# Will this change to a Trainium2 kernel pass its check?

The kernel runs 3 model parts in a row (gemma1b, dsv2, olmo1) on the 8 cores of one Trainium2 chip. It is written with Tile and Bass and kept as a source tree under src/, which a build step joins into one file. The check builds it, runs it in the instruction-level simulator with the race detector on, and compares the outputs with a reference. The source before the change passes.

## The change

~~~diff
--- a/src/common/setup.py
+++ b/src/common/setup.py
@@ -1,7 +1,7 @@
 import numpy as np
 from concourse import bass, mybir
 from src.common.arena import BF16, F32, WEIGHT, half
-from src.common.consts import ALU, EPS, FAR, GAINS, LATER, ROWS
+from src.common.consts import ALU, FAR, GAINS, LATER, LOG_EXP, ROWS
 from src.common import tables
 I32 = mybir.dt.int32
 AT = WEIGHT + 138496
@@ -24,6 +24,7 @@
     return t
 def load_first(nc, ins, c, t):
     nc.scalar.dma_start(c.ident32[:], t.tables[:, 0:128])
+    nc.scalar.preload_act_table_set(LOG_EXP)
     for name, (first, rows, _, _) in GAINS.items():
         if first < LATER:
             nc.scalar.dma_start(t.grow[first : first + rows, :], ins[name].rearrange("(r d) -> r d", d=128))
@@ -55,14 +56,9 @@
             dve.up(nc.vector.tensor_scalar(c.gain[:, at : at + count], got[:, at - first : at - first + count], added, factor, ALU.add, ALU.mult))
 def fill_first(nc, lanes, arena, c, t):
     b = arena.banks
-    uses = [c.eps, c.ident, c.ones, c.ident32, c.gain, c.cos1, c.sin1, c.cosq, c.sinq, t.grow, t.own, t.query, b[0], b[2]]
+    uses = [c.ident, c.gain, c.cos1, c.sin1, c.cosq, c.sinq, t.grow, t.own, t.query, b[0], b[2]]
     with lanes.section("setup", uses) as s:
         pe, act, dve = s.pe, s.act, s.dve
-        nc.vector.memset(c.ones[:], 1.0)
-        for i, value in enumerate(EPS):
-            nc.vector.memset(c.eps[:, i : i + 1], value)
-        ident = dve.up(nc.vector.tensor_copy(c.ident[:], c.ident32[:]))
-        nc.tensor.wait_ge(dve.sem, ident)
         rows = pe.up(nc.tensor.transpose(half(b[0])[:, 0:LATER], t.grow[:LATER, :], c.ident[:LATER, :LATER]))
         for i in range(2):
             last = nc.tensor.transpose(half(b[2])[:, 64 * i : 64 * i + 48], t.own[:48, i, :], c.ident[:48, :48])
--- a/src/common/softmax.py
+++ b/src/common/softmax.py
@@ -1,15 +1,20 @@
 from src.common.consts import ACT, ALU
 LOW = -3.0e38
-def rows(nc, s, bank, mask, masked, p, normed, st, ready, scale=1.0):
+def exps(nc, s, groups, scale=1.0):
     act, dve = s.act, s.dve
-    nc.vector.wait_ge(s.pe.sem, ready)
-    top = dve.up(nc.vector.tensor_tensor_reduce(masked, bank, mask, 1.0, LOW, ALU.add, ALU.max, st[:, 0:1]))
-    nc.vector.wait_ge(dve.sem, top)
-    top = dve.up(nc.vector.tensor_scalar(st[:, 1:2], st[:, 0:1], -scale, None, ALU.mult))
-    nc.scalar.wait_ge(dve.sem, top)
-    got = act.up(nc.scalar.activation(p, masked, ACT.Exp, bias=st[:, 1:2], scale=scale, accum_out=st[:, 2:3]))
-    nc.vector.wait_ge(act.sem, got)
-    inv = dve.up(nc.vector.reciprocal(st[:, 3:4], st[:, 2:3]))
-    nc.vector.wait_ge(dve.sem, inv)
-    return dve.up(nc.vector.tensor_scalar(normed, p, st[:, 3:4], None, ALU.mult))
+    tops = []
+    for bank, mask, masked, _, st, ready in groups:
+        nc.vector.wait_ge(s.pe.sem, ready)
+        top = dve.up(nc.vector.tensor_tensor_reduce(masked, bank, mask, 1.0, LOW, ALU.add, ALU.max, st[:, 0:1]))
+        nc.vector.wait_ge(dve.sem, top)
+        tops.append(dve.up(nc.vector.tensor_scalar(st[:, 1:2], st[:, 0:1], -scale, None, ALU.mult)))
+    counts = []
+    for (_, _, masked, p, st, _), top in zip(groups, tops):
+        nc.scalar.wait_ge(dve.sem, top)
+        counts.append(act.up(nc.scalar.activation(p, masked, ACT.Exp, bias=st[:, 1:2], scale=scale)))
+    return counts
+def sums(nc, ones, bank, weights, tiles):
+    for k in range(tiles):
+        last = nc.tensor.matmul(bank, ones[:, :], weights(k), start=k == 0, stop=k == tiles - 1)
+    return last
 
--- a/src/dsv2/mix.py
+++ b/src/dsv2/mix.py
@@ -1,16 +1,24 @@
-from src.common import ffn
+from src.common import ffn, softmax
+from src.common.consts import ALU
 from src.dsv2.config import TILES
 def run(env, m):
-    nc, lanes, c, b = env.nc, env.lanes, env.c, env.banks
-    with lanes.section("dsv2.mix", [m.v, m.pt, m.mix, m.wo, m.part, *b[:6]]) as s:
+    nc, c, b = env.nc, env.c, env.banks
+    with env.lanes.section("dsv2.mix", [m.v, m.pt, m.inv, m.mix, m.wo, m.part, c.ones, *b[:7]]) as s:
         pe, dve = s.pe, s.dve
-        ready = []
+        for h in range(2):
+            total = softmax.sums(nc, c.ones, b[6][:, 256 * h : 256 * h + 256], lambda k: m.pt[:, h, k, :], 2)
+        total = pe.up(total)
         for h in range(2):
             for k in range(2):
                 last = nc.tensor.matmul(b[h][:, :256], m.v[:, k, 128 * h : 128 * h + 128], m.pt[:, h, k, :], start=k == 0, stop=k == 1)
-            full = pe.up(last)
-            nc.vector.wait_ge(pe.sem, full)
-            ready.append(dve.up(nc.vector.tensor_copy(m.mix[:, h, :], b[h][:, :256])))
+            pe.up(last)
+        nc.vector.wait_ge(pe.sem, total)
+        inv = dve.up(nc.vector.reciprocal(m.inv[:].rearrange("p h q -> p (h q)"), b[6][:, :]))
+        nc.vector.wait_ge(dve.sem, inv)
+        ready = []
+        for h in range(2):
+            nc.vector.wait_ge(pe.sem, total + 1 + h)
+            ready.append(dve.up(nc.vector.tensor_tensor(m.mix[:, h, :], b[h][:, :256], m.inv[:, h, :], ALU.mult)))
         ffn.lower(
             nc, s, b[2:6], range(TILES), 2,
             lambda n, k: m.wo[:, k, 128 * n : 128 * n + 128],
--- a/src/dsv2/plan.py
+++ b/src/dsv2/plan.py
@@ -28,8 +28,8 @@
     "t": (A + 47008, [128, 2, 256], F32),
     "sm": (W + 146688, [128, 4, 256], F32),
     "st": (A + 53888, [128, 16], F32),
-    "p": (W + 138496, [128, 4, 256], F32),
-    "pn": (W + 142592, [128, 4, 256], BF16),
+    "p": (W + 138496, [128, 4, 256], BF16),
+    "inv": (W + 140544, [128, 2, 256], F32),
     "pt": (W + 144640, [128, 2, 2, 256], BF16),
     "part": (A + 37088, [128, 8, 16, 32], BF16),
     "sums": (A + 22848, [128, 8, 16, 32], BF16),
--- a/src/dsv2/scores.py
+++ b/src/dsv2/scores.py
@@ -2,21 +2,22 @@
 from src.common.arena import half
 def run(env, m):
     nc, lanes, c, b = env.nc, env.lanes, env.c, env.banks
-    with lanes.section("dsv2.scores", [m.q, m.kn, m.kr, m.sm, m.p, m.pn, m.pt, m.st, c.mask2, c.ident, *b[:6]]) as s:
+    with lanes.section("dsv2.scores", [m.q, m.kn, m.kr, m.sm, m.p, m.pt, m.st, c.mask2, c.ident, *b[:6]]) as s:
         pe, act, dve = s.pe, s.act, s.dve
-        full = []
+        groups = []
         for i in range(4):
             h, q = i // 2, slice(128 * (i % 2), 128 * (i % 2) + 128)
             nc.tensor.matmul(b[i][:, :256], m.q[:, h, q], m.kn[:, h, :], start=True, stop=False)
-            full.append(pe.up(nc.tensor.matmul(b[i][:, :256], m.q[:, 2, q], m.kr[:, h, :], start=False, stop=True)))
+            full = pe.up(nc.tensor.matmul(b[i][:, :256], m.q[:, 2, q], m.kr[:, h, :], start=False, stop=True))
+            groups.append((b[i][:, :256], c.mask2[:, i % 2, :], m.sm[:, i, :], m.p[:, i, :], m.st[:, 2 * i : 2 * i + 2], full))
+        counts = softmax.exps(nc, s, groups)
         for i in range(4):
             h, at = i // 2, 128 * (i % 2)
-            done = softmax.rows(nc, s, b[i][:, :256], c.mask2[:, i % 2, :], m.sm[:, i, :], m.p[:, i, :], m.pn[:, i, :], m.st[:, 4 * i : 4 * i + 4], full[i])
-            nc.tensor.wait_ge(dve.sem, done)
+            nc.tensor.wait_ge(act.sem, counts[i])
             for k in range(2):
-                last = nc.tensor.transpose(half(b[4 + h])[:, 256 * k + at : 256 * k + at + 128], m.pn[:, i, 128 * k : 128 * k + 128], c.ident[:, :])
+                last = nc.tensor.transpose(half(b[4 + h])[:, 256 * k + at : 256 * k + at + 128], m.p[:, i, 128 * k : 128 * k + 128], c.ident[:, :])
             flipped = pe.up(last)
             if i % 2:
-                nc.scalar.wait_ge(pe.sem, flipped)
-                act.up(nc.scalar.copy(m.pt[:, h, :, :].rearrange("p k q -> p (k q)"), half(b[4 + h])[:, :512]))
+                nc.vector.wait_ge(pe.sem, flipped)
+                dve.up(nc.vector.tensor_copy(m.pt[:, h, :, :].rearrange("p k q -> p (k q)"), half(b[4 + h])[:, :512]))
 
--- a/src/gemma1b/entry.py
+++ b/src/gemma1b/entry.py
@@ -1,32 +1,43 @@
 from concourse import bass
 from src.common import norms
 from src.common.arena import half
-from src.common.consts import ALU, gain
+from src.common.consts import ALU, EPS, gain
 from src.gemma1b.config import OWN, TILES, TURN
 def load(nc, ins, m, pid):
     nc.sync.dma_start(m.xo[:OWN, :], ins["gemma1b_x"].rearrange("(j c) d -> c j d", c=8)[bass.ds(pid, 1), :, :].rearrange("o j d -> (o j) d"))
-def run(env, m):
+def root(env, m):
     nc, lanes, c, b = env.nc, env.lanes, env.c, env.banks
-    with lanes.section("gemma.entry", [m.xo, m.xt, m.sq, m.xg, m.rs, m.hmine, c.ident, c.ones, c.gain, c.eps, b[6], b[7]]) as s:
+    with lanes.section("gemma.root", [m.xo, m.xt, m.sq, m.rs, c.ident, c.ident32, c.ones, c.eps, b[6], b[7]]) as s:
         pe, act, dve = s.pe, s.act, s.dve
+        nc.vector.memset(c.ones[:], 1.0)
+        for i, value in enumerate(EPS):
+            nc.vector.memset(c.eps[:, i : i + 1], value)
+        ident = dve.up(nc.vector.tensor_copy(c.ident[:], c.ident32[:]))
+        nc.tensor.wait_ge(dve.sem, ident)
         for k in range(TILES):
             last = nc.tensor.transpose(half(b[6])[:, 48 * k : 48 * k + 48], m.xo[:OWN, 128 * k : 128 * k + 128], c.ident[:OWN, :OWN])
         own = pe.up(last)
-        nc.vector.wait_ge(pe.sem, own)
-        xt = dve.up(nc.vector.tensor_copy(m.xt[:].rearrange("p n t -> p (n t)"), half(b[6])[:, 0:432]))
-        nc.scalar.wait_ge(dve.sem, xt)
-        sq = act.up(norms.squares(nc, m.sq[:], m.xt[:]))
-        nc.vector.wait_ge(dve.sem, xt)
-        xg = dve.up(nc.vector.tensor_tensor(m.xg[:], m.xt[:], norms.over_tokens(gain(c, "gemma1b_g_a"), OWN), ALU.mult))
+        flat = lambda t: t[:].rearrange("p n t -> p (n t)")
+        nc.scalar.wait_ge(pe.sem, own)
+        sq = act.up(norms.squares(nc, flat(m.sq), half(b[6])[:, 0:432]))
+        nc.vector.wait_ge(act.sem, sq)
+        dve.up(nc.vector.tensor_copy(flat(m.xt), half(b[6])[:, 0:432]))
         nc.tensor.wait_ge(act.sem, sq)
         total = pe.up(norms.total(nc, c.ones, b[7][:, :OWN], lambda k: m.sq[:, k, :], TILES))
-        root = norms.root(nc, s, m.rs[:], b[7][:, :OWN], c.eps[:, 0:1], (pe, total))
-        nc.vector.wait_ge(act.sem, root)
+        norms.root(nc, s, m.rs[:], b[7][:, :OWN], c.eps[:, 0:1], (pe, total))
+def run(env, m):
+    nc, lanes, c = env.nc, env.lanes, env.c
+    with lanes.section("gemma.entry", [m.xt, m.xg, m.rs, m.hmine, c.gain]) as s:
+        dve = s.dve
+        xg = dve.up(nc.vector.tensor_tensor(m.xg[:], m.xt[:], norms.over_tokens(gain(c, "gemma1b_g_a"), OWN), ALU.mult))
         nc.vector.wait_ge(dve.sem, xg)
         halves = lambda ap: ap.rearrange("p n (s t) -> p s n t", s=2)
         for i in range(2):
             got = dve.up(nc.vector.tensor_tensor(m.hmine[:, i, :, :], halves(m.xg[:])[:, i, :, :], norms.over_tiles(m.rs[:, TURN * i : TURN * i + TURN], TILES), ALU.mult))
         nc.vector.wait_ge(dve.sem, got)
-        copies = m.hmine[:, 0:2, :, :].rearrange("p s n t -> p (s n t)").unsqueeze(1).to_broadcast([128, 3, 432])
-        dve.up(nc.vector.tensor_copy(m.hmine[:, 2:8, :, :].rearrange("p (r s) n t -> p r (s n t)", r=3), copies))
+        nc.scalar.wait_ge(dve.sem, got)
+        pair = lambda ap: ap.rearrange("p s n t -> p (s n t)")
+        copies = pair(m.hmine[:, 0:2, :, :]).unsqueeze(1).to_broadcast([128, 2, 432])
+        dve.up(nc.vector.tensor_copy(m.hmine[:, 2:6, :, :].rearrange("p (r s) n t -> p r (s n t)", r=2), copies))
+        s.act.up(nc.scalar.copy(pair(m.hmine[:, 6:8, :, :]), pair(m.hmine[:, 0:2, :, :])))
 
--- a/src/gemma1b/mix.py
+++ b/src/gemma1b/mix.py
@@ -1,15 +1,20 @@
-from src.common import ffn
+from src.common import ffn, softmax
+from src.common.consts import ALU
 from src.gemma1b.config import QUERIES as Q, TILES
 def run(env, m):
     nc, b = env.nc, env.banks
-    with env.lanes.section("gemma.mix", [m.v, m.pt, m.mix, m.wo, m.yhead, b[0], b[1], b[3], *b[4:8]]) as s:
+    with env.lanes.section("gemma.mix", [m.v, m.pt, m.inv, m.mix, m.wo, m.yhead, env.c.ones, *b]) as s:
         ready = []
+        total = s.pe.up(softmax.sums(nc, env.c.ones, b[2][:, :Q], lambda i: m.pt[:, i, :], 3))
+        nc.vector.wait_ge(s.pe.sem, total)
+        inv = s.dve.up(nc.vector.reciprocal(m.inv[:], b[2][:, :Q]))
         for part in range(2):
             for i in range(3):
                 last = nc.tensor.matmul(b[part][:, :Q], m.v[:, i, 128 * part : 128 * part + 128], m.pt[:, i, :], start=i == 0, stop=i == 2)
             full = s.pe.up(last)
             nc.vector.wait_ge(s.pe.sem, full)
-            ready.append(s.dve.up(nc.vector.tensor_copy(m.mix[:, part, :], b[part][:, :Q])))
+            nc.vector.wait_ge(s.dve.sem, inv)
+            ready.append(s.dve.up(nc.vector.tensor_tensor(m.mix[:, part, :], b[part][:, :Q], m.inv[:], ALU.mult)))
         ffn.lower(
             nc, s, b[3:8], range(TILES), 2,
             lambda n, k: m.wo[:, k, 128 * n : 128 * n + 128],
--- a/src/gemma1b/plan.py
+++ b/src/gemma1b/plan.py
@@ -26,8 +26,8 @@
     "qrs": (A + 19008, [128, 192], F32),
     "qt": (A + 19776, [128, 2, 192], BF16),
     "sm": (A + 20544, [128, 2, 384], F32),
-    "p": (A + 23616, [128, 2, 384], F32),
-    "pn": (A + 26688, [128, 2, 384], BF16),
+    "p": (A + 23616, [128, 2, 384], BF16),
+    "inv": (A + 25152, [128, 192], F32),
     "pt": (A + 28224, [128, 3, 192], BF16),
     "st": (A + 29376, [128, 16], F32),
     "mix": (A + 29440, [128, 2, 192], BF16),
--- a/src/gemma1b/scores.py
+++ b/src/gemma1b/scores.py
@@ -4,21 +4,15 @@
 ROWS = 2 * OWN
 def run(env, m):
     nc, lanes, c, b = env.nc, env.lanes, env.c, env.banks
-    uses = [m.qt, m.kvall, m.vt, m.v, m.sm, m.p, m.pn, m.pt, m.st, c.mask1, c.ident, *b[:5]]
+    uses = [m.qt, m.kvall, m.vt, m.v, m.sm, m.p, m.pt, m.st, c.mask1, c.ident, *b[:5]]
     with lanes.section("gemma.scores", uses) as s:
         pe, act, dve = s.pe, s.act, s.dve
         ready = []
+        packed = dve.up(nc.vector.tensor_copy(m.vt[:].rearrange("p n (c t) -> p c n t", c=8), m.kvall[:, :, 2:4, :]))
         for g in range(2):
             for part in range(2):
                 last = nc.tensor.matmul(b[g][:ROWS, :384], m.qt[:, part, ROWS * g : ROWS * g + ROWS], m.kvall[:, :, part, :], start=part == 0, stop=part == 1)
-                if g + part == 0:
-                    env.stream.tick()
             ready.append(pe.up(last))
-        packed = dve.up(nc.vector.tensor_copy(m.vt[:].rearrange("p n (c t) -> p c n t", c=8), m.kvall[:, :, 2:4, :]))
-        done = []
-        for g in range(2):
-            st = m.st[:ROWS, 4 * g : 4 * g + 4]
-            done.append(softmax.rows(nc, s, b[g][:ROWS, :384], c.mask1[:ROWS, g, :], m.sm[:ROWS, g, :], m.p[:ROWS, g, :], m.pn[:ROWS, g, :], st, ready[g]))
         nc.tensor.wait_ge(dve.sem, packed)
         for i in range(3):
             for part in range(2):
@@ -26,16 +20,13 @@
         values = pe.up(last)
         nc.scalar.wait_ge(pe.sem, values)
         act.up(nc.scalar.copy(m.v[:].rearrange("p i e -> p (i e)"), half(b[4])[:, :768]))
+        groups = [(b[g][:ROWS, :384], c.mask1[:ROWS, g, :], m.sm[:ROWS, g, :], m.p[:ROWS, g, :], m.st[:ROWS, 2 * g : 2 * g + 2], ready[g]) for g in range(2)]
+        counts = softmax.exps(nc, s, groups)
         for g in range(2):
-            nc.tensor.wait_ge(dve.sem, done[g])
+            nc.tensor.wait_ge(act.sem, counts[g])
             for i in range(3):
-                last = nc.tensor.transpose(half(b[2 + g])[:, ROWS * i : ROWS * i + ROWS], m.pn[:ROWS, g, 128 * i : 128 * i + 128], c.ident[:ROWS, :ROWS])
+                last = nc.tensor.transpose(half(b[2 + g])[:, ROWS * i : ROWS * i + ROWS], m.p[:ROWS, g, 128 * i : 128 * i + 128], c.ident[:ROWS, :ROWS])
             flipped = pe.up(last)
-            dst, src = m.pt[:, :, ROWS * g : ROWS * g + ROWS], half(b[2 + g])[:, 0 : 3 * ROWS].rearrange("p (i q) -> p i q", i=3)
-            if g:
-                nc.vector.wait_ge(pe.sem, flipped)
-                dve.up(nc.vector.tensor_copy(dst, src))
-            else:
-                nc.scalar.wait_ge(pe.sem, flipped)
-                act.up(nc.scalar.copy(dst, src))
+            nc.vector.wait_ge(pe.sem, flipped)
+            dve.up(nc.vector.tensor_copy(m.pt[:, :, ROWS * g : ROWS * g + ROWS], half(b[2 + g])[:, 0 : 3 * ROWS].rearrange("p (i q) -> p i q", i=3)))
 
--- a/src/olmo1/config.py
+++ b/src/olmo1/config.py
@@ -3,6 +3,7 @@
 PAIRS = HEADS * SEQS
 SCALE = 0.088388348
 def cached(pair):
-    h, seq = divmod(pair, SEQS)
-    return seq * HEADS + h
+    h, col = divmod(pair, SEQS)
+    core, token = divmod(col, OWN)
+    return (8 * token + core) * HEADS + h
 
--- a/src/olmo1/mix.py
+++ b/src/olmo1/mix.py
@@ -1,14 +1,22 @@
 from src.common.consts import ALU
 from src.olmo1.config import PAIRS, cached
 def run(env, m):
-    nc, lanes, c, b = env.nc, env.lanes, env.c, env.banks
-    with lanes.section("olmo.mix", [m.v, m.pt, m.vt, m.t, m.mix, b[4], b[5]]) as s:
+    nc, b = env.nc, env.banks
+    with env.lanes.section("olmo.mix", [m.v, m.pt, m.vt, m.t, m.inv, m.mix, b[4], b[5]]) as s:
         pe, dve = s.pe, s.dve
         for pair in range(PAIRS):
             last = nc.tensor.matmul(b[5][:, pair : pair + 1], m.v[:, cached(pair), :], m.pt[:, pair : pair + 1], start=True, stop=True)
         full = pe.up(last)
-        t = dve.up(nc.vector.tensor_tensor(m.t[:], m.vt[:], b[4][:, :PAIRS], ALU.mult))
+        new, past = b[4][:, :PAIRS], b[4][:, 128 : 128 + PAIRS]
+        t = dve.up(nc.vector.tensor_copy(m.inv[:], new))
         nc.vector.wait_ge(dve.sem, t)
+        t = dve.up(nc.vector.tensor_tensor(m.inv[:], m.inv[:], past, ALU.add))
+        fresh = dve.up(nc.vector.tensor_tensor(m.t[:], m.vt[:], new, ALU.mult))
+        nc.vector.wait_ge(dve.sem, t)
+        inv = dve.up(nc.vector.reciprocal(m.inv[:], m.inv[:]))
         nc.vector.wait_ge(pe.sem, full)
-        dve.up(nc.vector.tensor_tensor(m.mix[:].rearrange("p h t -> p (h t)"), b[5][:, :PAIRS], m.t[:], ALU.add))
+        nc.vector.wait_ge(dve.sem, max(fresh, inv))
+        t = dve.up(nc.vector.tensor_tensor(m.t[:], m.t[:], b[5][:, :PAIRS], ALU.add))
+        nc.vector.wait_ge(dve.sem, t)
+        dve.up(nc.vector.tensor_tensor(m.mix[:].rearrange("p h t -> p (h t)"), m.t[:], m.inv[:], ALU.mult))
 
--- a/src/olmo1/output.py
+++ b/src/olmo1/output.py
@@ -4,7 +4,7 @@
 def residual(env, m):
     nc, c, b = env.nc, env.c, env.banks
     with env.lanes.section("olmo.residual", [m.res, m.resp, m.x, c.ident, b[4]]) as s:
-        packed = s.dve.up(nc.vector.tensor_copy(m.resp[:].rearrange("p n (t r) -> p r n t", r=8), m.res[:]))
+        packed = s.dve.up(nc.vector.tensor_copy(m.resp[:].rearrange("p n (r t) -> p r n t", r=8), m.res[:]))
         nc.tensor.wait_ge(s.dve.sem, packed)
         for n in range(2):
             last = nc.tensor.transpose(half(b[4])[:SEQS, 128 * n : 128 * n + 128], m.resp[:, n, :], c.ident[:, :])
@@ -23,5 +23,7 @@
 def buffer(env):
     return env.nc.dram_tensor("y2_all", [8, SEQS, 256], BF16)
 def store(env, every, out):
-    env.nc.sync.dma_start(out.rearrange("b (r n) -> r b n", r=8), every[:, :, :])
+    rows = every.rearrange("r (c j) n -> r c j n", c=8)
+    for r in range(8):
+        env.nc.sync.dma_start(out.rearrange("(j c) (r n) -> r c j n", c=8, r=8)[r], rows[r])
 
--- a/src/olmo1/plan.py
+++ b/src/olmo1/plan.py
@@ -21,8 +21,8 @@
     "prod": (A + 16736, [128, 96], F32),
     "s": (A + 17120, [128, 96], F32),
     "st": (A + 17504, [128, 16], F32),
-    "p": (A + 17568, [128, 128], F32),
-    "pn": (A + 18080, [128, 128], BF16),
+    "p": (A + 17568, [128, 128], BF16),
+    "inv": (A + 17824, [128, 96], F32),
     "pt": (A + 18336, [128, 96], BF16),
     "new": (A + 18528, [128, 128], F32),
     "t": (A + 19040, [128, 96], F32),
--- a/src/olmo1/scores.py
+++ b/src/olmo1/scores.py
@@ -1,42 +1,37 @@
+from concourse import mybir
+from src.common.arena import half
 from src.common.consts import ACT, ALU
-from src.common.arena import half
 from src.olmo1.config import PAIRS, SCALE, cached
-from concourse import mybir
-def run(env, m):
-    nc, lanes, c, b = env.nc, env.lanes, env.c, env.banks
-    uses = [m.k, m.qr, m.s, m.st, m.p, m.pn, m.pt, m.new, c.ident, c.ident32, b[0], b[1], b[2], b[3], b[4]]
-    with lanes.section("olmo.scores", uses) as s:
-        pe, act, dve = s.pe, s.act, s.dve
+def products(env, m):
+    nc, c, b = env.nc, env.c, env.banks
+    with env.lanes.section("olmo.products", [m.k, m.qr, m.s, c.ident32, b[0], b[1]]) as s:
         for pair in range(PAIRS):
             last = nc.tensor.matmul(b[0][:, pair : pair + 1], m.k[:, cached(pair), :], m.qr[:, pair : pair + 1], start=True, stop=True)
-        full = pe.up(last)
-        nc.vector.wait_ge(pe.sem, full)
-        copied = dve.up(nc.vector.tensor_copy(m.s[:], b[0][:, :PAIRS]))
-        nc.tensor.wait_ge(dve.sem, copied)
-        rows = pe.up(nc.tensor.transpose(b[1][:PAIRS, :128], m.s[:, :], c.ident32[:, :]))
+        full = s.pe.up(last)
+        nc.vector.wait_ge(s.pe.sem, full)
+        copied = s.dve.up(nc.vector.tensor_copy(m.s[:], b[0][:, :PAIRS]))
+        nc.tensor.wait_ge(s.dve.sem, copied)
+        s.pe.up(nc.tensor.transpose(b[1][:PAIRS, :128], m.s[:, :], c.ident32[:, :]))
+def weights(env, m):
+    nc, b = env.nc, env.banks
+    with env.lanes.section("olmo.weights", [m.st, m.p, m.new, b[1], b[3]]) as s:
+        act, dve = s.act, s.dve
         st = lambda i: m.st[:PAIRS, i : i + 1]
-        nc.vector.wait_ge(pe.sem, rows)
         a = dve.up(nc.vector.reduce_max(st(0), b[1][:PAIRS, :128], axis=mybir.AxisListType.X))
         nc.vector.wait_ge(dve.sem, a)
         a = dve.up(nc.vector.tensor_tensor(st(1), st(0), b[3][:PAIRS, 0:1], ALU.max))
         nc.vector.wait_ge(dve.sem, a)
         a = dve.up(nc.vector.tensor_scalar(st(2), st(1), -SCALE, None, ALU.mult))
         nc.scalar.wait_ge(dve.sem, a)
-        act.up(nc.scalar.activation(m.p[:PAIRS, :], b[1][:PAIRS, :128], ACT.Exp, bias=st(2), scale=SCALE, accum_out=st(3)))
-        e = act.up(nc.scalar.activation(st(4), b[3][:PAIRS, 0:1], ACT.Exp, bias=st(2), scale=SCALE))
-        nc.vector.wait_ge(act.sem, e)
-        a = dve.up(nc.vector.tensor_tensor(st(5), st(3), st(4), ALU.add))
-        nc.vector.wait_ge(dve.sem, a)
-        a = dve.up(nc.vector.reciprocal(st(6), st(5)))
-        nc.vector.wait_ge(dve.sem, a)
-        a = dve.up(nc.vector.tensor_scalar(m.pn[:PAIRS, :], m.p[:PAIRS, :], st(6), None, ALU.mult))
-        nc.tensor.wait_ge(dve.sem, a)
-        flipped = pe.up(nc.tensor.transpose(half(b[2])[:, :PAIRS], m.pn[:PAIRS, :], c.ident[:PAIRS, :PAIRS]))
-        nc.scalar.wait_ge(pe.sem, flipped)
-        act.up(nc.scalar.copy(m.pt[:], half(b[2])[:, :PAIRS]))
-        a = dve.up(nc.vector.tensor_tensor(st(7), st(4), st(6), ALU.mult))
-        nc.vector.wait_ge(dve.sem, a)
-        a = dve.up(nc.vector.tensor_copy(m.new[:PAIRS, :], st(7).to_broadcast([PAIRS, 128])))
-        nc.tensor.wait_ge(dve.sem, a)
-        pe.up(nc.tensor.matmul(b[4][:, :PAIRS], m.new[:PAIRS, :], c.ident32[:PAIRS, :PAIRS], start=True, stop=True))
+        act.up(nc.scalar.activation(m.p[:PAIRS, :], b[1][:PAIRS, :128], ACT.Exp, bias=st(2), scale=SCALE))
+        act.up(nc.scalar.activation(m.new[:PAIRS, :], b[3][:PAIRS, 0:1].to_broadcast([PAIRS, 128]), ACT.Exp, bias=st(2), scale=SCALE))
+def flip(env, m):
+    nc, c, b = env.nc, env.c, env.banks
+    with env.lanes.section("olmo.flip", [m.p, m.pt, m.new, c.ident, c.ident32, c.ones, b[2], b[4]]) as s:
+        flipped = s.pe.up(nc.tensor.transpose(half(b[2])[:, :PAIRS], m.p[:PAIRS, :], c.ident[:PAIRS, :PAIRS]))
+        nc.vector.wait_ge(s.pe.sem, flipped)
+        copied = s.dve.up(nc.vector.tensor_copy(m.pt[:], half(b[2])[:, :PAIRS]))
+        nc.tensor.matmul(b[4][:, :PAIRS], m.new[:PAIRS, :], c.ident32[:PAIRS, :PAIRS], start=True, stop=True)
+        nc.tensor.wait_ge(s.dve.sem, copied)
+        s.pe.up(nc.tensor.matmul(b[4][:, 128 : 128 + PAIRS], c.ones[:, :], m.pt[:, :], start=True, stop=True))
 
--- a/src/olmo1/token.py
+++ b/src/olmo1/token.py
@@ -10,7 +10,7 @@
             for h in range(HEADS):
                 at = PAIRS * (i % 2) + SEQS * h
                 for k in range(TILES):
-                    last = nc.tensor.matmul(bank[:, at : at + SEQS], w[:, k, 128 * h : 128 * h + 128], m.hall[:, :, k, :].rearrange("p c t -> p t c"), start=k == 0, stop=k == TILES - 1)
+                    last = nc.tensor.matmul(bank[:, at : at + SEQS], w[:, k, 128 * h : 128 * h + 128], m.hall[:, :, k, :], start=k == 0, stop=k == TILES - 1)
             if i:
                 full = pe.up(last)
             if i == 1:
--- a/src/schedule.py
+++ b/src/schedule.py
@@ -43,7 +43,7 @@
     with tc.manual_schedule():
         gemma_attention(env, g, d, t)
         gemma_ffn(env, g, d)
-        dsv2_attention(env, d, g)
+        dsv2_attention(env, d, g, o)
         dsv2_out(env, d, g, o)
         d_ffn.first(env, d)
         env.stream.gate()
@@ -57,9 +57,10 @@
     pid = nc.sync.partition_id()
     g_entry.load(nc, env.ins, g, pid)
     setup.load_own(nc, env.ins, env.c, t, pid)
-    stream.run(g_layer.attention_loads(env, g))
-    nc.scalar.preload_act_table_set(LOG_EXP)
+    *first, wo = g_layer.attention_loads(env, g)
+    stream.run(first)
     with Round(tc, [g.hq[:], g.kvall[:], g.ysums[:], g.hall[:]]) as r:
+        g_entry.root(env, g)
         setup.fill_first(nc, env.lanes, env.arena, env.c, t)
         g_entry.run(env, g)
         r.scatter(0, g.hmine[:])
@@ -69,6 +70,7 @@
         setup.mask(nc, env.lanes, env.c, t)
         g_queries.run(env, g)
         stream.gate()
+        stream.batch(*wo)
         stream.run(g_layer.lift_loads(env, g))
         g_scores.run(env, g)
         g_mix.run(env, g)
@@ -88,32 +90,34 @@
     stream.batch(*more["w_kv"])
     stream.batch(*more["w_q"])
     d_ffn.prepare(env, d)
-    stream.batch(d_layer.lift_loads(env, d)[0])
+    stream.batch(*d_layer.lift_loads(env, d)[:2])
     g_ffn.lower(env, g)
-def dsv2_attention(env, d, g):
+def dsv2_attention(env, d, g, o):
     nc, tc, stream = env.nc, env.tc, env.stream
     more = d_layer.lift_loads(env, d)
     with Round(tc, [g.sumsa[:], d.hall[:], d.latall[:]]) as r:
         r.scatter(0, g.parta[:])
         d_layer.pack(env, d)
         nc.scalar.preload_act_table_set(GELU)
-        g_ffn.lift_piece(env, g, 0, 6)
+        g_ffn.lift_piece(env, g, 0, 3)
         nc.scalar.preload_act_table_set(LOG_EXP)
         g_fold.run(env, g, second=False)
         stream.gate()
-        stream.batch(*more[1:3])
+        stream.batch(*more[2:4])
         d_entry.run(env, d)
         r.gather(1, d.h[:])
         d_latent.run(env, d)
         r.gather(2, d.lat[:])
         nc.scalar.preload_act_table_set(GELU)
-        g_ffn.lift_piece(env, g, 6, 7)
+        g_ffn.lift_piece(env, g, 3, 7)
         nc.scalar.preload_act_table_set(LOG_EXP)
         d_queries.run(env, d)
         stream.gate()
-        stream.batch(*more[3:])
+        stream.batch(*more[4:])
         d_ffn.prepare_lower(env, d)
         stream.batch(*d_layer.lower_loads(env, d))
+        stream.batch(*o_layer.loads(env, o)["k0"])
+        stream.batch(*o_layer.loads(env, o)["k1"])
         d_keys.run(env, d)
     d_scores.run(env, d)
     d_mix.run(env, d)
@@ -122,11 +126,12 @@
         r.scatter(0, d.part[:])
         g_ffn.lower_piece(env, g, 0, 9)
         r.scatter(2, g.partb[:])
+        o_cache.run(env, o, 0, 16)
         d_attn_out.run(env, d)
         env.stream.gate()
-        env.stream.batch(*o_layer.loads(env, o)["k0"])
+        env.stream.batch(*o_layer.loads(env, o)["qkv"][:1])
         r.gather(1, d.h[:])
-        o_cache.run(env, o, 0, 24)
+        o_cache.run(env, o, 16, 56)
         g_fold.run(env, g, second=True)
 def tail(env, g, d, o, outs, more):
     nc, tc, stream = env.nc, env.tc, env.stream
@@ -138,7 +143,6 @@
         nc.scalar.preload_act_table_set(LOG_EXP)
         d_fold.run(env, d, second=False)
         stream.gate()
-        stream.batch(*more["qkv"][1:])
         stream.batch(*more["v"])
         stream.batch(*more["wo"])
         o_entry.run(env, o, d.y1t)
@@ -151,11 +155,13 @@
         d_ffn.lift_piece(env, d, 2, 6)
         nc.scalar.preload_act_table_set(LOG_EXP)
         o_token.run(env, o)
-        o_cache.run(env, o, 24, 96)
+        o_cache.run(env, o, 56, 96)
         o_output.residual(env, o)
         d_ffn.lower_piece(env, d, 0, 16)
         r.scatter(3, d.partb[:])
-        o_scores.run(env, o)
+        o_scores.products(env, o)
+        o_scores.weights(env, o)
+        o_scores.flip(env, o)
         o_mix.run(env, o)
         r.gather(2, o.mix[:])
         d_fold.run(env, d, second=True)
~~~

## Review

The change alters loads, softmax sums and tiles in three models and the token order of olmo1. Which files does src/ hold, so that the sides of each altered access can be found?

~~~text
$ wc -l src/*
    1 src/NAME
  206 src/build.py
   22 src/common/arena.py
   38 src/common/consts.py
   11 src/common/env.py
   39 src/common/exchange.py
   46 src/common/ffn.py
   32 src/common/heads.py
   17 src/common/leave.py
   17 src/common/norms.py
   37 src/common/order.py
  115 src/common/setup.py
   14 src/common/softmax.py
   28 src/common/stream.py
   19 src/common/tables.py
   25 src/dsv2/attn_out.py
    7 src/dsv2/config.py
   18 src/dsv2/entry.py
   41 src/dsv2/ffn.py
   13 src/dsv2/fold.py
   33 src/dsv2/keys.py
   25 src/dsv2/latent.py
   18 src/dsv2/layer.py
   19 src/dsv2/mix.py
   11 src/dsv2/output.py
   47 src/dsv2/plan.py
   26 src/dsv2/queries.py
   21 src/dsv2/scores.py
   41 src/gemma1b/attn_out.py
    8 src/gemma1b/config.py
   31 src/gemma1b/entry.py
   38 src/gemma1b/ffn.py
   26 src/gemma1b/fold.py
   25 src/gemma1b/keys.py
   13 src/gemma1b/layer.py
   18 src/gemma1b/mix.py
   11 src/gemma1b/output.py
   50 src/gemma1b/plan.py
   21 src/gemma1b/queries.py
   40 src/gemma1b/scores.py
   17 src/main.py
   22 src/olmo1/cache.py
    7 src/olmo1/config.py
   24 src/olmo1/entry.py
   10 src/olmo1/layer.py
   13 src/olmo1/mix.py
   26 src/olmo1/output.py
   35 src/olmo1/plan.py
   41 src/olmo1/scores.py
   31 src/olmo1/token.py
  166 src/schedule.py
 1660 total
~~~

The listing names 51 small files, with src/schedule.py at 166 lines as the place where sections are ordered. In which order do sections, weight batches and rounds stand before the change, up to line 100 of src/schedule.py?

~~~text
$ cat -n src/schedule.py | sed -n '24,100p'
24	import src.olmo1.cache as o_cache
25	import src.olmo1.entry as o_entry
26	import src.olmo1.layer as o_layer
27	import src.olmo1.mix as o_mix
28	import src.olmo1.output as o_output
29	import src.olmo1.plan as o_plan
30	import src.olmo1.scores as o_scores
31	import src.olmo1.token as o_token
32	from src.common import setup
33	from src.common.consts import GELU, LOG_EXP, SILU
34	from src.common.env import Env
35	from src.common.exchange import Round, on_rank0
36	def run(tc, ins, outs, stack):
37	    nc = tc.nc
38	    env = Env(tc, ins, stack)
39	    g = env.arena.lay("gemma", g_plan.TABLE)
40	    d = env.arena.lay("dsv2", d_plan.TABLE)
41	    o = env.arena.lay("olmo", o_plan.TABLE)
42	    t = setup.place(nc, env.arena)
43	    with tc.manual_schedule():
44	        gemma_attention(env, g, d, t)
45	        gemma_ffn(env, g, d)
46	        dsv2_attention(env, d, g)
47	        dsv2_out(env, d, g, o)
48	        d_ffn.first(env, d)
49	        env.stream.gate()
50	        more = o_layer.loads(env, o)
51	        env.stream.batch(*more["k1"])
52	        env.stream.batch(*more["qkv"])
53	        tail(env, g, d, o, outs, more)
54	def gemma_attention(env, g, d, t):
55	    nc, tc, stream = env.nc, env.tc, env.stream
56	    setup.load_first(nc, env.ins, env.c, t)
57	    pid = nc.sync.partition_id()
58	    g_entry.load(nc, env.ins, g, pid)
59	    setup.load_own(nc, env.ins, env.c, t, pid)
60	    stream.run(g_layer.attention_loads(env, g))
61	    nc.scalar.preload_act_table_set(LOG_EXP)
62	    with Round(tc, [g.hq[:], g.kvall[:], g.ysums[:], g.hall[:]]) as r:
63	        setup.fill_first(nc, env.lanes, env.arena, env.c, t)
64	        g_entry.run(env, g)
65	        r.scatter(0, g.hmine[:])
66	        g_keys.run(env, g)
67	        r.gather(1, g.kvo[:])
68	        setup.load_rest(nc, env.ins, env.c, t)
69	        setup.mask(nc, env.lanes, env.c, t)
70	        g_queries.run(env, g)
71	        stream.gate()
72	        stream.run(g_layer.lift_loads(env, g))
73	        g_scores.run(env, g)
74	        g_mix.run(env, g)
75	        r.scatter(2, g.yhead[:])
76	        g_attn_out.run(env, g)
77	        stream.gate()
78	        more = d_layer.attention_loads(env, d)
79	        stream.batch(*more["w_o"], *more["w_lift"])
80	        r.gather(3, g.h2[:])
81	        setup.fill_rest(nc, env.lanes, env.arena, env.c, t)
82	def gemma_ffn(env, g, d):
83	    stream = env.stream
84	    g_ffn.lift(env, g)
85	    stream.gate()
86	    stream.run(g_layer.lower_loads(env, g))
87	    more = d_layer.attention_loads(env, d)
88	    stream.batch(*more["w_kv"])
89	    stream.batch(*more["w_q"])
90	    d_ffn.prepare(env, d)
91	    stream.batch(d_layer.lift_loads(env, d)[0])
92	    g_ffn.lower(env, g)
93	def dsv2_attention(env, d, g):
94	    nc, tc, stream = env.nc, env.tc, env.stream
95	    more = d_layer.lift_loads(env, d)
96	    with Round(tc, [g.sumsa[:], d.hall[:], d.latall[:]]) as r:
97	        r.scatter(0, g.parta[:])
98	        d_layer.pack(env, d)
99	        nc.scalar.preload_act_table_set(GELU)
100	        g_ffn.lift_piece(env, g, 0, 6)
~~~

What order do the lines from 101 to the end of src/schedule.py give for the dsv2 output and the tail with olmo1?

~~~text
$ cat -n src/schedule.py | sed -n '101,166p'
101	        nc.scalar.preload_act_table_set(LOG_EXP)
102	        g_fold.run(env, g, second=False)
103	        stream.gate()
104	        stream.batch(*more[1:3])
105	        d_entry.run(env, d)
106	        r.gather(1, d.h[:])
107	        d_latent.run(env, d)
108	        r.gather(2, d.lat[:])
109	        nc.scalar.preload_act_table_set(GELU)
110	        g_ffn.lift_piece(env, g, 6, 7)
111	        nc.scalar.preload_act_table_set(LOG_EXP)
112	        d_queries.run(env, d)
113	        stream.gate()
114	        stream.batch(*more[3:])
115	        d_ffn.prepare_lower(env, d)
116	        stream.batch(*d_layer.lower_loads(env, d))
117	        d_keys.run(env, d)
118	    d_scores.run(env, d)
119	    d_mix.run(env, d)
120	def dsv2_out(env, d, g, o):
121	    with Round(env.tc, [d.sums[:], d.hall2[:], g.sumsb[:]]) as r:
122	        r.scatter(0, d.part[:])
123	        g_ffn.lower_piece(env, g, 0, 9)
124	        r.scatter(2, g.partb[:])
125	        d_attn_out.run(env, d)
126	        env.stream.gate()
127	        env.stream.batch(*o_layer.loads(env, o)["k0"])
128	        r.gather(1, d.h[:])
129	        o_cache.run(env, o, 0, 24)
130	        g_fold.run(env, g, second=True)
131	def tail(env, g, d, o, outs, more):
132	    nc, tc, stream = env.nc, env.tc, env.stream
133	    y0, y1, y2 = g_output.buffer(env), d_output.buffer(env), o_output.buffer(env)
134	    with Round(tc, [d.sumsa[:], o.hall[:], o.mixall[:], d.sumsb[:], o.res[:], y0[:], y1[:], y2[:]]) as r:
135	        r.scatter(0, d.parta[:])
136	        nc.scalar.preload_act_table_set(SILU)
137	        d_ffn.lift_piece(env, d, 0, 2)
138	        nc.scalar.preload_act_table_set(LOG_EXP)
139	        d_fold.run(env, d, second=False)
140	        stream.gate()
141	        stream.batch(*more["qkv"][1:])
142	        stream.batch(*more["v"])
143	        stream.batch(*more["wo"])
144	        o_entry.run(env, o, d.y1t)
145	        r.gather(1, o.h[:])
146	        r.scatter(4, d.y1t[:, :, 0:6].rearrange("p (s n) t -> p s n t", s=8))
147	        g_output.rows(env, g)
148	        r.to_rank0(5, g.nat[:48, :])
149	        on_rank0(tc, lambda: g_output.store(env, y0, outs[0]))
150	        nc.scalar.preload_act_table_set(SILU)
151	        d_ffn.lift_piece(env, d, 2, 6)
152	        nc.scalar.preload_act_table_set(LOG_EXP)
153	        o_token.run(env, o)
154	        o_cache.run(env, o, 24, 96)
155	        o_output.residual(env, o)
156	        d_ffn.lower_piece(env, d, 0, 16)
157	        r.scatter(3, d.partb[:])
158	        o_scores.run(env, o)
159	        o_mix.run(env, o)
160	        r.gather(2, o.mix[:])
161	        d_fold.run(env, d, second=True)
162	        d_output.rows(env, d)
163	        r.to_rank0(6, d.nat[:32, :])
164	        o_output.project(env, o)
165	        r.to_rank0(7, o.y[:48, :])
166	        on_rank0(tc, lambda: (d_output.store(env, y1, outs[1]), o_output.store(env, y2, outs[2])))
~~~

The listing showed src/common/stream.py at 28 lines, and the change adds batches and removes a stream tick. How do run, batch, tick and gate order the weight loads?

~~~text
$ cat -n src/common/stream.py | sed -n '1,28p'
1	class Stream:
2	    DEPTH = 8
3	    def __init__(self, tc):
4	        self.tc, self.turn = tc, 0
5	        self.sems = [tc.alloc_semaphore(f"stream{i}") for i in range(self.DEPTH)]
6	        self.pace, self.ticks, self.need = tc.alloc_semaphore("pace"), 0, 0
7	    def tick(self):
8	        self.tc.nc.tensor.nop().then_inc(self.pace, 1)
9	        self.ticks += 1
10	    def gate(self):
11	        self.need = self.ticks
12	    def batch(self, *loads):
13	        sem = self.sems[self.turn % self.DEPTH]
14	        tensors = list({id(load[0]): load[0] for load in loads}.values())
15	        with self.tc.tile_critical(name=f"load{self.turn}", done={(sem, 16 * len(loads)): [t[:] for t in tensors]}):
16	            if self.need:
17	                self.tc.nc.sync.wait_ge(self.pace, self.need)
18	                self.need = 0
19	            for tensor, source, *dst in loads:
20	                self.tc.nc.sync.dma_start(dst[0] if dst else tensor[:], source).then_inc(sem, 16)
21	        self.turn += 1
22	    def run(self, batches):
23	        for loads in batches:
24	            self.batch(*loads)
25	def pieces(tensor, source, cuts, dst=None):
26	    dst = tensor[:] if dst is None else dst
27	    edges = [0, *cuts, source.shape[1]]
28	    return [(tensor, source[:, a:z, :], dst[:, a:z, :]) for a, z in zip(edges, edges[1:])]
~~~

The listing showed src/common/order.py at 37 lines, where lanes and sections are likely defined. What does a section declare and which waits does it make for the tiles it is given?

~~~text
$ cat -n src/common/order.py | sed -n '1,37p'
1	ENGINES = ("pe", "act", "dve", "pool")
2	class Line:
3	    def __init__(self, sem):
4	        self.sem, self.n = sem, 0
5	    def up(self, ins):
6	        ins.then_inc(self.sem, 1)
7	        self.n += 1
8	        return self.n
9	class Section:
10	    def __init__(self, tc, name, sems, uses):
11	        self.tc, self.name, self.uses, self.done = tc, name, list(uses), {}
12	        self.lines = {e: Line(sems[e]) for e in ENGINES}
13	        self.early = set()
14	    def __enter__(self):
15	        self.pe, self.act, self.dve, self.pool = (self.lines[e] for e in ENGINES)
16	        self.ctx = self.tc.tile_critical(name=self.name, done=self.done)
17	        self.ctx.__enter__()
18	        return self
19	    def free(self, line, count, *tensors):
20	        self.done.setdefault((line.sem, count), []).extend(t[:] for t in tensors)
21	        self.early |= {id(t) for t in tensors}
22	    def __exit__(self, *exc):
23	        if exc[0] is None:
24	            last = [t[:] for t in self.uses if id(t) not in self.early]
25	            for line in self.lines.values():
26	                if line.n:
27	                    self.done.setdefault((line.sem, line.n), []).extend(last)
28	        return self.ctx.__exit__(*exc)
29	class Lanes:
30	    RING = 4
31	    def __init__(self, tc):
32	        self.tc, self.turn = tc, 0
33	        self.sets = [{e: tc.alloc_semaphore(f"lane_{e}{i}") for e in ENGINES} for i in range(self.RING)]
34	    def section(self, name, uses):
35	        sems = self.sets[self.turn % self.RING]
36	        self.turn += 1
37	        return Section(self.tc, name, sems, uses)
~~~

The listing gave src/dsv2/plan.py 47 lines, and the change makes p BF16, adds inv and drops pn there. Which offsets do the dsv2 tiles take, and which neighbours border the new inv and p?

~~~text
$ cat -n src/dsv2/plan.py | sed -n '1,47p'
1	from src.common.arena import BF16, F32, WEIGHT as W, WORK as A
2	TABLE = {
3	    "wkv": (W + 69312, [128, 16, 576], BF16),
4	    "wq": (W + 87744, [128, 16, 384], BF16),
5	    "wqr": (W + 100032, [128, 16, 128], BF16),
6	    "lift": (W + 104128, [128, 4, 512], BF16),
7	    "wo": (W + 108224, [128, 2, 2048], BF16),
8	    "gate": (W + 116416, [128, 11040], BF16),
9	    "up": (W, [128, 11040], BF16),
10	    "down": (W + 22080, [128, 6, 2048], BF16),
11	    "wkr": (A + 25152, [128, 16, 128], BF16),
12	    "hall": (W + 138496, [128, 8, 16, 32], BF16),
13	    "xg": (A + 13280, [128, 16, 32], F32),
14	    "sq": (A + 15328, [128, 16, 32], BF16),
15	    "lv": (A + 13280, [128, 4, 256], BF16),
16	    "h": (A + 16352, [128, 16, 32], BF16),
17	    "rs": (A + 17376, [128, 32], F32),
18	    "lat": (A + 17504, [128, 5, 32], BF16),
19	    "latg": (A + 17824, [128, 4, 32], F32),
20	    "lsq": (A + 18336, [128, 4, 32], BF16),
21	    "lrs": (A + 18592, [128, 32], F32),
22	    "mix": (A + 18720, [128, 2, 256], BF16),
23	    "latall": (A + 29920, [128, 8, 5, 32], BF16),
24	    "q": (A + 32480, [128, 3, 256], BF16),
25	    "kn": (A + 34016, [128, 2, 256], BF16),
26	    "kr": (A + 35040, [128, 2, 256], BF16),
27	    "v": (A + 36064, [128, 2, 256], BF16),
28	    "t": (A + 47008, [128, 2, 256], F32),
29	    "sm": (W + 146688, [128, 4, 256], F32),
30	    "st": (A + 53888, [128, 16], F32),
31	    "p": (W + 138496, [128, 4, 256], F32),
32	    "pn": (W + 142592, [128, 4, 256], BF16),
33	    "pt": (W + 144640, [128, 2, 2, 256], BF16),
34	    "part": (A + 37088, [128, 8, 16, 32], BF16),
35	    "sums": (A + 22848, [128, 8, 16, 32], BF16),
36	    "x1": (A + 32480, [128, 16, 32], F32),
37	    "hall2": (A + 3328, [128, 8, 16, 32], BF16),
38	    "act": (A + 34560, [128, 3, 208], F32),
39	    "hida": (A + 19744, [128, 6, 48], BF16),
40	    "hidb": (A, [128, 6, 208], BF16),
41	    "parta": (A + 23232, [128, 8, 16, 6], BF16),
42	    "sumsa": (A + 24768, [128, 8, 16, 6], BF16),
43	    "partb": (A + 37920, [128, 8, 16, 26], BF16),
44	    "sumsb": (A + 44576, [128, 8, 16, 26], BF16),
45	    "y1t": (A + 51232, [128, 16, 32], BF16),
46	    "nat": (A + 37088, [128, 2048], BF16),
47	}
~~~

The listing gave src/olmo1/plan.py 35 lines, and the change makes p BF16 and puts a new inv in place of pn there. Which offsets do the olmo1 tiles take, in particular the key pieces loaded earlier by the change?

~~~text
$ cat -n src/olmo1/plan.py | sed -n '1,35p'
1	from src.common.arena import BF16, F32, WEIGHT as W, WORK as A
2	TABLE = {
3	    "k": (W + 71232, [128, 96, 128], BF16),
4	    "v": (W + 46656, [128, 96, 128], BF16),
5	    "wq": (W + 95808, [128, 16, 256], BF16),
6	    "wk": (W + 104000, [128, 16, 256], BF16),
7	    "wv": (W + 138496, [128, 16, 256], BF16),
8	    "wo0": (W + 112192, [128, 8, 256], BF16),
9	    "wo1": (W + 146688, [128, 8, 256], BF16),
10	    "mean": (A + 11520, [128, 6], F32),
11	    "cen": (A + 11552, [128, 16, 6], F32),
12	    "cg": (A + 11936, [128, 16, 6], F32),
13	    "sq": (A + 12320, [128, 16, 6], BF16),
14	    "rs": (A + 12512, [128, 8], F32),
15	    "h": (A + 12544, [128, 16, 6], BF16),
16	    "hall": (A + 13280, [128, 8, 16, 6], BF16),
17	    "qk": (A + 14816, [128, 192], BF16),
18	    "turned": (A + 15200, [128, 192], F32),
19	    "qr": (A + 15968, [128, 192], BF16),
20	    "vt": (A + 16352, [128, 96], F32),
21	    "prod": (A + 16736, [128, 96], F32),
22	    "s": (A + 17120, [128, 96], F32),
23	    "st": (A + 17504, [128, 16], F32),
24	    "p": (A + 17568, [128, 128], F32),
25	    "pn": (A + 18080, [128, 128], BF16),
26	    "pt": (A + 18336, [128, 96], BF16),
27	    "new": (A + 18528, [128, 128], F32),
28	    "t": (A + 19040, [128, 96], F32),
29	    "mix": (A + 19424, [128, 2, 48], BF16),
30	    "mixall": (A + 52256, [128, 8, 2, 48], BF16),
31	    "res": (A + 30400, [128, 8, 2, 6], BF16),
32	    "resp": (A + 30592, [128, 2, 48], BF16),
33	    "x": (A + 30784, [128, 256], BF16),
34	    "y": (A + 31296, [128, 256], BF16),
35	}
~~~

The two plans gave the offsets before the change; with the diff, dsv2 p, inv, pt and sm end at W+140544, W+142592, W+146688 and W+150784. Lines 51 and 52 of src/schedule.py stay in the change, so k1 and the first entry of qkv are loaded there again. What do the lines of src/olmo1/layer.py load?

~~~text
$ grep -rnE . src/olmo1/layer.py
1:def loads(env, m):
2:    rows = lambda name: env.ins["olmo1_" + name].rearrange("(k p) n -> p k n", p=128)
3:    cache = lambda name: env.ins["olmo1_" + name].rearrange("b h s e -> s (b h) e")
4:    k, wo = cache("k_past"), rows("w_o")
5:    return {
6:        "k0": [(m.k, k[:, :48, :], m.k[:, :48, :])], "k1": [(m.k, k[:, 48:, :], m.k[:, 48:, :])],
7:        "qkv": [(m.wq, rows("w_q")), (m.wk, rows("w_k")), (m.wv, rows("w_v"))],
8:        "v": [(m.v, cache("v_past"))],
9:        "wo": [(m.wo0, wo[:, 0:8, :]), (m.wo1, wo[:, 8:16, :])],
10:    }
~~~

src/olmo1/layer.py lines 6 and 7 showed k1 as columns 48 to 95 of m.k and qkv as wq, wk and wv; the change loads k1 in dsv2_attention and once more on line 51. Does src/olmo1/cache.py change m.k in place, and in which pair order?

~~~text
$ cat -n src/olmo1/cache.py | sed -n '1,22p'
1	from src.common.arena import half
2	from src.olmo1.config import PAIRS
3	def run(env, m, first=0, last=PAIRS, banks=(6, 7)):
4	    nc, lanes, c, b = env.nc, env.lanes, env.c, [env.banks[i] for i in banks]
5	    with lanes.section("olmo.cache", [m.k, c.ident, *b]) as s:
6	        pe, act, dve = s.pe, s.act, s.dve
7	        freed = []
8	        for g, at in enumerate(range(first, last, 8)):
9	            bank = half(b[g % len(b)])
10	            if g >= len(b):
11	                line, count = freed[g - len(b)]
12	                nc.tensor.wait_ge(line.sem, count)
13	            for i in range(8):
14	                end = nc.tensor.transpose(bank[:, 128 * i : 128 * i + 128], m.k[:, at + i, :], c.ident[:, :])
15	            full = pe.up(end)
16	            dst = m.k[:, at : at + 8, :].rearrange("p n e -> p (n e)")
17	            if g % 2:
18	                nc.vector.wait_ge(pe.sem, full)
19	                freed.append((dve, dve.up(nc.vector.tensor_copy(dst, bank))))
20	            else:
21	                nc.scalar.wait_ge(pe.sem, full)
22	                freed.append((act, act.up(nc.scalar.copy(dst, bank))))
~~~

src/olmo1/cache.py lines 13 to 22 transpose m.k in place, so the repeated load of columns 48 to 95 on line 51 comes after columns 48 to 55 were turned by the range 16 to 56. Since k0 and k1 cover W+71232 to W+95808, does any code still read wkv or wq after that load?

~~~text
$ grep -rnE 'm\.(wkv|wkr|wqr|wq|lift)\b' src/dsv2
src/dsv2/latent.py:6:    uses = [m.h, m.wkv, m.wkr, m.lat, m.latg, m.lsq, m.lrs, c.ones, c.gain, c.eps, b[5], b[6]]
src/dsv2/latent.py:11:                w = m.wkv[:, k, 128 * n : 128 * n + 128] if n < L else m.wkr[:, k, :]
src/dsv2/queries.py:5:    with lanes.section("dsv2.queries", [m.hall, m.wq, m.wqr, m.q, m.t, c.turn32, c.cos2, c.sin2, *b[:4]]) as s:
src/dsv2/queries.py:10:                w = m.wqr[:, k, :] if n == 2 else m.wq[:, k, 192 * n : 192 * n + 128]
src/dsv2/layer.py:5:    return {name: [(w, rows(env, name))] for w, name in ((m.wkv, "w_kv"), (m.wq, "w_q"), (m.lift, "w_lift"), (m.wo, "w_o"))}
src/dsv2/layer.py:8:    with env.lanes.section("dsv2.pack", [m.wq, m.wkv, m.wqr, m.wkr]) as s:
src/dsv2/layer.py:9:        kv = m.wkv[:, :, 512:576].unsqueeze(2).to_broadcast([128, 16, 2, 64])
src/dsv2/layer.py:10:        s.pool.up(nc.gpsimd.tensor_copy(m.wkr[:].rearrange("p k (r e) -> p k r e", r=2), kv))
src/dsv2/layer.py:11:        q = m.wq[:].rearrange("p k (h e) -> p k h e", h=2)[:, :, :, 128:192]
src/dsv2/layer.py:12:        s.pool.up(nc.gpsimd.tensor_copy(m.wqr[:].rearrange("p k (h e) -> p k h e", h=2), q))
src/dsv2/keys.py:5:    with lanes.section("dsv2.keys", [m.latall, m.lv, m.lift, m.kn, m.kr, m.v, m.t, c.turn32, c.cos2, c.sin2, *b[3:8]]) as s:
src/dsv2/keys.py:13:                last = nc.tensor.matmul(b[4 + h][:, :256], m.lift[:, k, 256 * h : 256 * h + 128], m.latall[:, :, k, :], start=k == 0, stop=k == L - 1)
src/dsv2/keys.py:20:                w = m.lift[:, k, :].rearrange("p (h e) -> p h e", h=2)[:, :, 128:256]
~~~

Past the new loads src/dsv2/keys.py line 13 reads lift, which ends at W+108224 from W+104128, and the search shows no later wkv or wq reader. The reload of k1 on line 51 is the weightiest hazard so far, with the range 16 to 56 turning columns 48 to 55 before it. Which sections in src/ read or write m.k, and does a later step turn those columns again?

~~~text
$ grep -rnE 'm\.k\b|o_cache|\"k[01]\"|qkv|cached\(' src
src/olmo1/mix.py:8:            last = nc.tensor.matmul(b[5][:, pair : pair + 1], m.v[:, cached(pair), :], m.pt[:, pair : pair + 1], start=True, stop=True)
src/olmo1/config.py:5:def cached(pair):
src/olmo1/layer.py:6:        "k0": [(m.k, k[:, :48, :], m.k[:, :48, :])], "k1": [(m.k, k[:, 48:, :], m.k[:, 48:, :])],
src/olmo1/layer.py:7:        "qkv": [(m.wq, rows("w_q")), (m.wk, rows("w_k")), (m.wv, rows("w_v"))],
src/olmo1/cache.py:5:    with lanes.section("olmo.cache", [m.k, c.ident, *b]) as s:
src/olmo1/cache.py:14:                end = nc.tensor.transpose(bank[:, 128 * i : 128 * i + 128], m.k[:, at + i, :], c.ident[:, :])
src/olmo1/cache.py:16:            dst = m.k[:, at : at + 8, :].rearrange("p n e -> p (n e)")
src/olmo1/scores.py:7:    uses = [m.k, m.qr, m.s, m.st, m.p, m.pn, m.pt, m.new, c.ident, c.ident32, b[0], b[1], b[2], b[3], b[4]]
src/olmo1/scores.py:11:            last = nc.tensor.matmul(b[0][:, pair : pair + 1], m.k[:, cached(pair), :], m.qr[:, pair : pair + 1], start=True, stop=True)
src/schedule.py:24:import src.olmo1.cache as o_cache
src/schedule.py:51:        env.stream.batch(*more["k1"])
src/schedule.py:52:        env.stream.batch(*more["qkv"])
src/schedule.py:127:        env.stream.batch(*o_layer.loads(env, o)["k0"])
src/schedule.py:129:        o_cache.run(env, o, 0, 24)
src/schedule.py:141:        stream.batch(*more["qkv"][1:])
src/schedule.py:154:        o_cache.run(env, o, 24, 96)
~~~

No code between the ranges turns columns 48 to 55 a second time: m.k is used by cache.py, layer.py and the score products in the listed lines. Does the check show wrong olmo1 values from the second k1 load, or does another hazard fire first?

## Verdict

1. The change loads k0 and k1 in dsv2_attention and turns m.k in ranges 0-16, 16-56 and 56-96. src/schedule.py lines 50 to 52 stay, so k1 is loaded again after d_ffn.first.
2. src/olmo1/cache.py lines 13 to 22 transpose m.k in place. src/olmo1/layer.py line 6 puts k1 in columns 48 to 95.
3. Before, turning stopped at 24, k1 came on line 51, and 24-96 followed. Now columns 48 to 55 are turned, then overwritten raw; 56-96 does not turn them again. The scores then multiply untransposed keys for those 8 pairs.
4. The cache section lists m.k in its done= and the later load writes m.k, so Tile makes that load wait for the section's listed values: likely no race, but wrong keys.
5. Memory: dsv2 p ends at W+140544, inv at W+142592, before pt at W+144640. olmo p ends at A+17824, inv at A+18208. k0 and k1 (W+71232 to W+95808) follow the last wkv and wq readers, latent.py and queries.py; keys.py reads lift from W+104128.
6. Order: gates need ticks already issued; the removed tick lowers the need. Moved ones, eps and ident writes precede fill_first.
7. Open: token order in entry and projection, collective internals, the tolerance and the olmo1 scales. The wrong keys likely exceed the tolerance.

Forecast: wrong values.

## The check

~~~text
tile_stack_gemma1b_dsv2_olmo1.py: 49 modules, 1533 lines
Relative error of output 0 in the simulator: 4.996e-03
Relative error of output 1 in the simulator: 6.588e-03
Relative error of output 2 in the simulator: 9.140e-02
E   AssertionError: relative error 9.140070e-02 > 2e-2 in output 2
E   assert 0.0914007046428739 < 0.02
1 failed
~~~

## Finding the cause

Output 2 alone fails, at 9.140e-02 against 2e-2, with no race or bad read named. Do lines 47 to 53 of the changed src/schedule.py still hold the second k1 load?

~~~text
$ cat -n src/schedule.py | sed -n '42,54p'
42	    t = setup.place(nc, env.arena)
43	    with tc.manual_schedule():
44	        gemma_attention(env, g, d, t)
45	        gemma_ffn(env, g, d)
46	        dsv2_attention(env, d, g, o)
47	        dsv2_out(env, d, g, o)
48	        d_ffn.first(env, d)
49	        env.stream.gate()
50	        more = o_layer.loads(env, o)
51	        env.stream.batch(*more["k1"])
52	        env.stream.batch(*more["qkv"])
53	        tail(env, g, d, o, outs, more)
54	def gemma_attention(env, g, d, t):
~~~

Which lines of the changed src/schedule.py load k0, k1, wq, wk and wv, and which call o_cache.run?

~~~text
$ grep -rnE 'k0|k1|qkv|o_cache\.run' src/schedule.py
35:from src.common.exchange import Round, on_rank0
51:        env.stream.batch(*more["k1"])
52:        env.stream.batch(*more["qkv"])
119:        stream.batch(*o_layer.loads(env, o)["k0"])
120:        stream.batch(*o_layer.loads(env, o)["k1"])
129:        o_cache.run(env, o, 0, 16)
132:        env.stream.batch(*o_layer.loads(env, o)["qkv"][:1])
134:        o_cache.run(env, o, 16, 56)
152:        r.to_rank0(5, g.nat[:48, :])
153:        on_rank0(tc, lambda: g_output.store(env, y0, outs[0]))
158:        o_cache.run(env, o, 56, 96)
169:        r.to_rank0(6, d.nat[:32, :])
171:        r.to_rank0(7, o.y[:48, :])
172:        on_rank0(tc, lambda: (d_output.store(env, y1, outs[1]), o_output.store(env, y2, outs[2])))
~~~

Besides the k1 load, the token order was left open. Do the residual and the stores in src/olmo1/output.py, as changed, use the same core-major order?

~~~text
$ cat -n src/olmo1/output.py | sed -n '1,29p'
1	from src.common.arena import BF16, half
2	from src.common.consts import ALU
3	from src.olmo1.config import SEQS
4	def residual(env, m):
5	    nc, c, b = env.nc, env.c, env.banks
6	    with env.lanes.section("olmo.residual", [m.res, m.resp, m.x, c.ident, b[4]]) as s:
7	        packed = s.dve.up(nc.vector.tensor_copy(m.resp[:].rearrange("p n (r t) -> p r n t", r=8), m.res[:]))
8	        nc.tensor.wait_ge(s.dve.sem, packed)
9	        for n in range(2):
10	            last = nc.tensor.transpose(half(b[4])[:SEQS, 128 * n : 128 * n + 128], m.resp[:, n, :], c.ident[:, :])
11	        full = s.pe.up(last)
12	        nc.vector.wait_ge(s.pe.sem, full)
13	        s.dve.up(nc.vector.tensor_copy(m.x[:SEQS, :], half(b[4])[:SEQS, :256]))
14	def project(env, m):
15	    nc, lanes, b = env.nc, env.lanes, env.banks
16	    with lanes.section("olmo.project", [m.mixall, m.wo0, m.wo1, m.x, m.y, b[6]]) as s:
17	        for r in range(8):
18	            for h in range(2):
19	                last = nc.tensor.matmul(b[6][:SEQS, :256], m.mixall[:, r, h, :], (m.wo0, m.wo1)[r // 4][:, 2 * (r % 4) + h, :], start=r + h == 0, stop=r + h == 8)
20	        full = s.pe.up(last)
21	        nc.vector.wait_ge(s.pe.sem, full)
22	        s.dve.up(nc.vector.tensor_tensor(m.y[:SEQS, :], b[6][:SEQS, :256], m.x[:SEQS, :], ALU.add))
23	def buffer(env):
24	    return env.nc.dram_tensor("y2_all", [8, SEQS, 256], BF16)
25	def store(env, every, out):
26	    rows = every.rearrange("r (c j) n -> r c j n", c=8)
27	    for r in range(8):
28	        env.nc.sync.dma_start(out.rearrange("(j c) (r n) -> r c j n", c=8, r=8)[r], rows[r])
~~~

The last lines show residual and stores in the same core-major order, and src/schedule.py lines 51, 120, 134 and 158 fix the event order. Does cutting the second k1 load on line 51 bring output 2 under 2e-2?

The message names output 2, the olmo1 output, at 9.140e-02 against 2e-2. In src/schedule.py line 120 loads k1, columns 48 to 95 of m.k. Line 134 runs o_cache.run from 16 to 56, and src/olmo1/cache.py transposes each column in place, so 48 to 55 are turned. Line 51 then loads k1 again and puts raw keys back into columns 48 to 55. Line 158 turns 56 to 95 and leaves those 8 columns untransposed, so 8 of the 96 pairs on each core get wrong scores. The change set this off when it added line 120 and moved the range bound to 56 while line 51 stayed. Before it, the ranges stopped at 24, inside k0, until line 51 had loaded k1.

~~~diff
--- a/src/schedule.py
+++ b/src/schedule.py
@@ -48,7 +48,6 @@
         d_ffn.first(env, d)
         env.stream.gate()
         more = o_layer.loads(env, o)
-        env.stream.batch(*more["k1"])
         env.stream.batch(*more["qkv"])
         tail(env, g, d, o, outs, more)
 def gemma_attention(env, g, d, t):
~~~

The check likely passes: columns 48 to 55 stay turned, and output 2 falls below 2e-2, likely near the error of outputs 0 and 1. Those two outputs likely keep 4.996e-03 and 6.588e-03, since the cut load touches olmo1 keys.

~~~text
tile_stack_gemma1b_dsv2_olmo1.py: 49 modules, 1532 lines
Relative error of output 0 in the simulator: 4.996e-03
Relative error of output 1 in the simulator: 6.588e-03
Relative error of output 2 in the simulator: 7.414e-03
1 passed
~~~

## Why

In src/schedule.py the change loads k1, columns 48 to 95 of the olmo1 tile m.k, on line 120 and turns columns 16 to 55 on line 134, while line 51 still loads k1 afterwards. src/olmo1/cache.py transposes m.k in place, so the second load puts raw keys back into columns 48 to 55, and line 158 turns only 56 to 95. The score products then read 8 untransposed columns. Output 2 failed at 9.140e-02 against 2e-2; with line 51 alone removed it passed at 7.414e-03. The runs isolate the second load, but print no columns; those follow from the source.

In these runs, output 2 failed when columns of m.k were loaded again after their in-place turn, and held when each column's last load preceded its single turn.

Read before the verdict: src/schedule.py:24-100, src/schedule.py:101-166, src/common/stream.py:1-28, src/common/order.py:1-37, src/dsv2/plan.py:1-47, src/olmo1/plan.py:1-35, src/olmo1/cache.py:1-22.
